# Will this change to a Trainium2 kernel pass its check?

The kernel runs 3 model parts in a row (gemma1b, dsv2, olmo1) on the 8 cores of one Trainium2 chip. It is written with Tile and Bass and kept as a source tree under src/, which a build step joins into one file. The check builds it, runs it in the instruction-level simulator with the race detector on, and compares the outputs with a reference. The source before the change passes.

## The change

~~~diff
--- a/src/dsv2/mlp.py
+++ b/src/dsv2/mlp.py
@@ -50,10 +50,11 @@
     e = k.banks.free[bank] = act_copy(k, out, y) if n % 2 else copy(k.dve, out, y)
     k.m["d_y part", g, n] = e
     if g and quad:
-        k.m["d_y", g, i] = [k.exchange.scatter(dst[:, :, i, :], src[:, :, i, :], "R p S c -> S p R c", after=[k.m["d_y part", g, n - 1], e])]
+        after = [k.m["d_y part", g, n - 1], e, k.m["y1T"]]
+        k.m["d_y", g, i] = [k.exchange.scatter(dst[:, :, i, :], src[:, :, i, :], "R p S c -> S p R c", after=after)]
 def send_first(k):
     src, dst, word = k.sb["d_y_src0"], k.sb["d_y_dst0"], "R p S i c -> S p R i c"
-    after = [*(k.m["d_y part", 0, n] for n in range(4)), k.m["xg", 1]]
+    after = [*(k.m["d_y part", 0, n] for n in range(4)), k.m["d_mix", 1]]
     sends = [k.exchange.scatter(dst[rows], src[rows], word, after=after) for rows in (slice(0, FIRST), slice(FIRST, 128))]
     k.m["d_y first"], k.m["d_y", 0, 0], k.m["d_y", 0, 1] = sends[0], sends, sends
 def _sums(k, g, bank, tokens, tiles):
--- a/src/dsv2/out.py
+++ b/src/dsv2/out.py
@@ -29,8 +29,7 @@
     dve.wait(t, k.m["gains"])
     by_tile = lambda a: a.rearrange("p (m t) -> p m t", m=2)
     a = k.banks.free[turn_bank] = tt(dve, by_tile(sb["xg_src"][:, g, 0:256]), by_tile(turned), over_tokens(k.g["d_m"], 128), ALU.mult)
-    before = [k.m["y0b", 2]] if g else []
-    k.m["xg", g] = k.exchange.gather(sb[f"xg{g}"].bitcast(I32)[:], sb["xg_src"].bitcast(I32)[:, g, :], "R p c -> S p R c", after=[a, k.m["x2 sums", g], *before])
+    k.m["xg", g] = k.exchange.gather(sb[f"xg{g}"].bitcast(I32)[:], sb["xg_src"].bitcast(I32)[:, g, :], "R p c -> S p R c", after=[a, k.m["x2 sums", g]])
     dve.wait(k.m["x2 sums", g])
     k.m["x2", g] = k.banks.free[bank] = copy(dve, sb["x2"][:, g, :], k.banks.acc(bank, 128, 256))
 def scales(k, g):
--- a/src/dsv2/plan.py
+++ b/src/dsv2/plan.py
@@ -19,8 +19,8 @@
     row("D", 0, ("lat_sq0", [128, 4, 128], BF), ("lat_r0", [128, 128], F32), ("d_prob0", [128, 2, 128], F32), ("d_probn0", [128, 2, 128], BF),
         ("d_probT0", [128, 2, 128], BF), ("d_v", [128, 2, 256], BF), ("d_mix0", [128, 8, 2, 128], BF))
     row("D", 8704, ("lat_sq1", [128, 4, 128], BF), ("lat_r1", [128, 128], F32), ("d_probn1", [128, 2, 256], BF), ("d_probT1", [128, 2, 256], BF))
-    row("D", 13280, ("d_mix1", [128, 8, 2, 128], BF))
-    row("D", 17376, ("xg1", [128, 8, 258], BF))
+    row("D", 13312, ("d_mix1", [128, 8, 2, 128], BF))
+    row("D", 49344, ("xg1", [128, 8, 258], BF))
     row("C", 41088, ("d_prob1", [128, 2, 256], F32))
     row("D", 27136, ("xg0", [128, 8, 258], BF), ("xg_src", [128, 2, 258], BF))
     row("D", 2560, ("x2_sq", [128, 2, 256], BF))
@@ -28,7 +28,6 @@
     row("D", 1024, ("d_a", [128, FF + PAD], BF))
     row("D", 3584, ("y1_tok", [128, 2, 256], BF), *((f"d_hid{g}", [128, 6, EACH], BF) for g in range(GROUPS)), ("x2b", [128, 2, 256], BF))
     row("D", 7680, ("y1f", [48, 256], BF))
-    row("D", 8704, *((f"d_y_src{g}", [128, 8, 2, EACH], BF) for g in range(GROUPS)))
-    for g, place_ in enumerate((21536, 32768)):
-        row("D", place_, (f"d_y_dst{g}", [128, 8, 2, EACH], BF))
+    for name, place_ in (("src0", 12800), ("src1", 17408), ("dst0", 8704), ("dst1", 32768)):
+        row("D", place_, (f"d_y_{name}", [128, 8, 2, EACH], BF))
 
--- a/src/olmo1/plan.py
+++ b/src/olmo1/plan.py
@@ -7,8 +7,8 @@
     row("A", 44160, ("y1T", [128, 8, 2, 48], BF))
     row("D", 46016, ("y1_first", [128, 2, 48], BF))
     row("D", 36864, ("o_v1", [128, 16, 128], BF))
-    at = row("D", 46272, ("o_v2", [128, 16, 128], BF), ("o_wo", [128, 16, 256], BF))
-    assert at == 58560
+    row("D", 21504, ("o_v2", [128, 16, 128], BF))
+    row("D", 50368, ("o_wo", [128, 16, 256], BF))
     at = row("D", 27168, ("o_e", [96, 128], F32), ("o_p", [96, 128], BF), ("o_pT", [128, 96], BF), ("o_qk", [128, 4, 48], BF),
              ("o_vT", [128, 96], F32), ("o_q", [128, 96], BF), ("o_qxk", [128, 96], F32))
     assert at <= 31232
--- a/src/phases/dsv2.py
+++ b/src/phases/dsv2.py
@@ -1,20 +1,20 @@
 from src.common import act_tables
+from src.common.warm import warm
 from src.dsv2 import attend, inputs, lift, mlp, out, project
 from src.gemma1b import finish
 from src.gemma1b import mlp as g_mlp
 from src.phases.mlp import late, late_gelu
 def stream_before(k):
     inputs.load_up(k, "gate", 0, after=[k.m["x1", 2], k.m["y_attn", 1]])
-    inputs.load_up(k, "gate", 4, after=k.m["y", 0].ready)
-    inputs.load_up(k, "gate", 8, 12, after=k.m["y", 1].ready)
+    inputs.load_up(k, "gate", 4, 8, after=k.m["y", 0].ready)
 def stream_behind(k, sent):
     if sent == "kvT":
         inputs.load_tiles(k, "w_o", 0, 16, k.m["kvT", 0].ready)
-        inputs.load_up(k, "up", 0, 4, after=k.m["w parts", 1].read)
-    elif sent == "d_mix":
-        inputs.load_up(k, "up", 8, 12, after=k.m["d_mix", 0].read)
+        inputs.load_up(k, "gate", 12)
+        inputs.load_up(k, "up", 0, 4, 8, after=k.m["w parts", 1].read)
     else:
-        inputs.load_down(k, k.m["xg", 0].read)
+        inputs.load_up(k, "up", 12, after=k.m["xg", 0].read)
+        inputs.load_down(k, ())
 def projections(k, g, banks):
     project.rotary(k, g, banks[0])
     for part, bank in zip((2, 0), banks[1:]):
@@ -35,6 +35,7 @@
     stream_behind(k, "kvT")
     late(k, 5)
     late(k, 6)
+    warm(k, 6, 2)
     lift.latent_squares(k, 0)
     for h, bank in ((0, 6), (1, 7)):
         lift.keys(k, 0, h, bank)
@@ -55,7 +56,6 @@
     project.query(k, 1, 1, banks[3])
     for h in (0, 1):
         attend.mix(k, 0, h, h)
-    stream_behind(k, "d_mix")
     take_projections(k, 1, banks, (7, 2))
     for g in (0, 1):
         finish.spread_rows(k, g)
@@ -63,6 +63,7 @@
     late_gelu(k)
 def second_half(k):
     out.seed(k, 0, 3)
+    warm(k, 8, 0)
     lift.latent_squares(k, 1)
     out.w_o(k, 0, 3)
     out.take(k, 0, 3)
--- a/src/phases/last.py
+++ b/src/phases/last.py
@@ -11,19 +11,18 @@
     mlp.hidden(k, 0, 0)
     for n in range(3):
         inputs.load_keys(k, n, k.m["up done", 2])
+    finish.start(k, 2, 6)
+    mlp.up(k, 0, 1, 0)
+    mlp.turn_hidden(k, 0, 0, True)
     out.w_o(k, 1, 4)
     out.take(k, 1, 4)
-    mlp.up(k, 0, 1, 0, 0, 8)
-    finish.start(k, 2, 6)
-    mlp.up(k, 0, 1, 0, 8)
-    mlp.turn_hidden(k, 0, 0, True)
     finish.late_scale(k, 6)
-    mlp.up(k, 0, 1, 1)
+    mlp.up(k, 0, 1, 1, 0, 4)
+    out.send(k, 1, 4, 5)
+    mlp.up(k, 0, 1, 1, 4)
     mlp.hidden(k, 0, 1)
     stream_for_olmo1(k)
     banks = (6, 7, 4, 5)
-    finish.late_end(k, 7)
-    out.send(k, 1, 4, 5)
     for n in (0, 1):
         mlp.down(k, 0, n, banks[n], (0,))
     mlp.turn_hidden(k, 0, 1, False)
@@ -32,6 +31,7 @@
     for n in range(4):
         mlp.down(k, 0, n, banks[n], (1,))
     mlp.send_first(k)
+    finish.late_end(k, 0)
 def stream_for_olmo1(k):
     for i in range(3):
         inputs.load_projection(k, i, [k.m["rows", "y0_0"], k.m["rows", "y0_1"], k.m["down 1", 2], k.m["seeded", 1]])
@@ -43,8 +43,7 @@
     project.prepare(k)
     finish.turn_rows(k, 2, (6, 7))
     for part in (4, 5):
-        inputs.load_values(k, part, k.m["y0 read"])
-    inputs.load_wo(k, k.m["d_mix", 1].read)
+        inputs.load_values(k, part, [k.m["y0 read"], k.m["y", 2].read])
     out.scales(k, 1)
     mlp.up(k, 1, 0, 0)
     mlp.up(k, 1, 0, 1)
@@ -55,6 +54,7 @@
     mlp.turn_hidden(k, 1, 0, True)
     mlp.up(k, 1, 1, 1)
     mlp.hidden(k, 1, 1)
+    inputs.load_wo(k, [k.m["d_up", 1, 1, 1], k.m["d_mix", 1].read])
     turn_keys(k, (4, 5), 0, 1)
     mlp.turn_hidden(k, 1, 1, True)
     turn_keys(k, (6, 7, 4, 5), 2, 3, 4, 5, 6, 7, 8)
~~~

## Review

The diff moves o_v2, xg1, d_mix1 and three of the four d_y tiles, writes the row of o_wo apart, and reorders loads and engine work. This look starts from the hunk of src/olmo1/plan.py: which tiles are placed there, and which rows share offsets with o_v2 at 21504 and o_wo at 50368?

~~~text
$ cat -n src/olmo1/plan.py | sed -n '1,60p'
1	from src.common.kit import BF, F32
2	def place(k):
3	    row = k.sb.row
4	    row("B", 0, ("o_kT", [128, 96, 128], BF), ("o_w", [128, 3, 16, 256], BF))
5	    at = row("C", 0, ("o_v0", [128, 64, 128], BF), ("o_c", [128, 16, 48], BF), ("o_sq", [128, 16, 48], BF), ("o_mix", [128, 8, 2, 48], BF))
6	    assert at <= 22656
7	    row("A", 44160, ("y1T", [128, 8, 2, 48], BF))
8	    row("D", 46016, ("y1_first", [128, 2, 48], BF))
9	    row("D", 36864, ("o_v1", [128, 16, 128], BF))
10	    at = row("D", 46272, ("o_v2", [128, 16, 128], BF), ("o_wo", [128, 16, 256], BF))
11	    assert at == 58560
12	    at = row("D", 27168, ("o_e", [96, 128], F32), ("o_p", [96, 128], BF), ("o_pT", [128, 96], BF), ("o_qk", [128, 4, 48], BF),
13	             ("o_vT", [128, 96], F32), ("o_q", [128, 96], BF), ("o_qxk", [128, 96], F32))
14	    assert at <= 31232
15	    row("D", 25632, ("o_cg", [128, 16, 48], BF))
16	    row("D", 31232, ("o_s", [128, 96], F32))
~~~

The diff also places xg1 at 49344, d_mix1 at 13312 and d_y tiles at 12800, 17408 and 8704. This look starts from the hunk of src/dsv2/plan.py: which tiles of that plan lie over those ranges?

~~~text
$ cat -n src/dsv2/plan.py | sed -n '1,60p'
1	from src.common.kit import BF, F32
2	from src.dsv2.config import EACH, FF, GROUPS, PAD
3	def place(k):
4	    row = k.sb.row
5	    row("C", 0, ("d_wq", [128, 9, 384], BF), ("d_wkv", [128, 9, 192], BF), ("d_lift", [128, 4, 512], BF), ("d_wo", [128, 16, 256], BF),
6	        ("d_down", [128, 6, 2048], BF))
7	    at = row("C", 24704, ("d_wq_raw", [128, 16, 384], BF), ("d_wkv_raw", [128, 16, 192], BF))
8	    assert at <= k.sb.at["d_down"] + 5 * 4096
9	    row("A", 0, ("d_gate", [128, 16 * FF], BF), ("d_up", [128, 16 * FF], BF))
10	    at = row("D", 43712, *((f"yr{h}", [128, 8, 11, 16], BF) for h in (0, 1)),
11	             *((f"kvT{h}", [128, 512], BF) for h in (0, 1)), *((f"kv_src{h}", [128, 64], BF) for h in (0, 1)),
12	             *((f"k_raw{h}", [128, 128], BF) for h in (0, 1)))
13	    at = row("D", at, ("qn", [128, 2, 256], BF), ("q_raw", [128, 256], BF), ("q_rot", [128, 256], BF), ("d_t1", [128, 128], F32),
14	        ("d_t2", [128, 128], F32), ("d_cosT", [128, 256], BF), ("d_sinT", [128, 256], BF), ("d_mix_src", [128, 2, 128], BF),
15	        ("k_rot", [128, 256], BF), ("kn", [128, 2, 256], BF), ("fold", [128, 384], F32))
16	    assert k.sb.at["fold"] == 58304 and at <= 60096
17	    row("D", 56768, ("fold2", [128, 384], F32))
18	    row("D", 60096, ("x2", [128, 2, 256], F32))
19	    row("D", 0, ("lat_sq0", [128, 4, 128], BF), ("lat_r0", [128, 128], F32), ("d_prob0", [128, 2, 128], F32), ("d_probn0", [128, 2, 128], BF),
20	        ("d_probT0", [128, 2, 128], BF), ("d_v", [128, 2, 256], BF), ("d_mix0", [128, 8, 2, 128], BF))
21	    row("D", 8704, ("lat_sq1", [128, 4, 128], BF), ("lat_r1", [128, 128], F32), ("d_probn1", [128, 2, 256], BF), ("d_probT1", [128, 2, 256], BF))
22	    row("D", 13280, ("d_mix1", [128, 8, 2, 128], BF))
23	    row("D", 17376, ("xg1", [128, 8, 258], BF))
24	    row("C", 41088, ("d_prob1", [128, 2, 256], F32))
25	    row("D", 27136, ("xg0", [128, 8, 258], BF), ("xg_src", [128, 2, 258], BF))
26	    row("D", 2560, ("x2_sq", [128, 2, 256], BF))
27	    row("D", 42176, ("d_th", [128, 384], F32))
28	    row("D", 1024, ("d_a", [128, FF + PAD], BF))
29	    row("D", 3584, ("y1_tok", [128, 2, 256], BF), *((f"d_hid{g}", [128, 6, EACH], BF) for g in range(GROUPS)), ("x2b", [128, 2, 256], BF))
30	    row("D", 7680, ("y1f", [48, 256], BF))
31	    row("D", 8704, *((f"d_y_src{g}", [128, 8, 2, EACH], BF) for g in range(GROUPS)))
32	    for g, place_ in enumerate((21536, 32768)):
33	        row("D", place_, (f"d_y_dst{g}", [128, 8, 2, EACH], BF))
~~~

With o_v2 being 16 x 128 x 2 = 4096 bytes it covers D 21504 to 25600. The new xg1 at 49344, 4128 bytes, ends at 53472 and so shares bytes with o_wo from 50368 and with kvT0, kvT1, kv_src, k_raw, qn and q_raw. The hazards are remote writes into xg1, dst0 and d_mix1 over old tiles, o_wo over xg1, o_v2 over unknown tiles, and queue order. Which other plans place tiles by row?

~~~text
$ grep -rnE 'row\(|EACH =|FIRST =|FIRST, |GROUPS' src
src/olmo1/plan.py:4:    row("B", 0, ("o_kT", [128, 96, 128], BF), ("o_w", [128, 3, 16, 256], BF))
src/olmo1/plan.py:5:    at = row("C", 0, ("o_v0", [128, 64, 128], BF), ("o_c", [128, 16, 48], BF), ("o_sq", [128, 16, 48], BF), ("o_mix", [128, 8, 2, 48], BF))
src/olmo1/plan.py:7:    row("A", 44160, ("y1T", [128, 8, 2, 48], BF))
src/olmo1/plan.py:8:    row("D", 46016, ("y1_first", [128, 2, 48], BF))
src/olmo1/plan.py:9:    row("D", 36864, ("o_v1", [128, 16, 128], BF))
src/olmo1/plan.py:10:    at = row("D", 46272, ("o_v2", [128, 16, 128], BF), ("o_wo", [128, 16, 256], BF))
src/olmo1/plan.py:12:    at = row("D", 27168, ("o_e", [96, 128], F32), ("o_p", [96, 128], BF), ("o_pT", [128, 96], BF), ("o_qk", [128, 4, 48], BF),
src/olmo1/plan.py:15:    row("D", 25632, ("o_cg", [128, 16, 48], BF))
src/olmo1/plan.py:16:    row("D", 31232, ("o_s", [128, 96], F32))
src/gemma1b/config.py:10:GROUPS, EACH = 3, 16
src/gemma1b/inputs.py:5:from src.gemma1b.config import FF, GROUPS, HIDDEN, KT, PAD, PARTS, WINDOW
src/gemma1b/inputs.py:20:def _by_row(k, name):
src/gemma1b/inputs.py:24:    batch.load(*_by_row(k, name))
src/gemma1b/inputs.py:27:    k.m[name] = k.stream.load(*_by_row(k, name), after)
src/gemma1b/inputs.py:35:    k.m["x48"] = [k.stream.load(x48[16 * g : 16 * g + 16, :], x[bass.ds(k.sp_pid * 16 + 128 * g, 16), :]) for g in range(GROUPS)]
src/gemma1b/plan.py:2:from src.gemma1b.config import EACH, FF, GROUPS, KT, OWN, PAD
src/gemma1b/plan.py:6:    row("A", 0, ("x_tok", [128, 3, 1152], BF), ("xT", [128, 9, 384], BF), ("w_k", [128, 9, 256], BF), ("w_v", [128, 9, 256], BF),
src/gemma1b/plan.py:9:    row("B", 0, ("w_gate", [128, KT * FF + PAD], BF), ("w_up", [128, KT * FF + PAD], BF), ("w_down", [128, 7, 1152], BF))
src/gemma1b/plan.py:10:    row("B", 24576, *((f"y0_side{g}", [128, KT, 128], BF) for g in (0, 1)))
src/gemma1b/plan.py:11:    row("D", 43712, ("y0_rows0", [128, 1152], BF))
src/gemma1b/plan.py:12:    row("D", 58560, ("y0_rows1", [128, 768], BF))
src/gemma1b/plan.py:13:    row("D", 59840, ("pairs", [128, 64], BF), ("pairs8", [64, 32], BF))
src/gemma1b/plan.py:15:    row("C", 22656, ("junk", [128, 3, 1152], BF), ("x48", [48, 1152], BF))
src/gemma1b/plan.py:16:    at = row("D", 0, ("mask", [128, 2, 384], BF), ("cos", [128, 3, 128], BF), ("sin", [128, 3, 128], BF), ("head_gains", [1, 512], BF),
src/gemma1b/plan.py:21:    at = row("D", at, ("mixT", [128, 2, 192], BF), ("cos_q", [128, 2, 128], BF), ("sin_q", [128, 2, 128], BF))
src/gemma1b/plan.py:23:    at = row("D", 32768, ("xo", [128, KT, OWN], BF), ("x1", [128, KT, OWN], F32), ("nsq", [128, KT, OWN], BF), ("yg", [128, KT, OWN], F32))
src/gemma1b/plan.py:24:    for g in range(GROUPS):
src/gemma1b/plan.py:25:        at = row("D", at, (f"h_src{g}", [128, KT, EACH], BF), (f"yr_src{g}", [128, KT + 2, EACH], BF))
src/gemma1b/plan.py:26:    at = row("D", at, ("y0_tok", [16, 1152], BF))
src/gemma1b/plan.py:28:    for g in range(GROUPS):
src/gemma1b/plan.py:29:        row("D", BLOCK * g + 4096, (f"y_src{g}", [128, 1152], BF), (f"y_dst{g}", [128, 1152], BF))
src/gemma1b/plan.py:30:    row("D", BLOCK * 2, ("hT2", [128, 8, KT, EACH], BF), ("hid2", [128, 7, 128], BF), ("gate2", [128, 7, 128], BF))
src/gemma1b/plan.py:31:    at = row("D", 43712, *((f"hT{g}", [128, 8, KT, EACH], BF) for g in (0, 1)), *((f"hid{g}", [128, 7, 128], BF) for g in (0, 1)),
src/common/arena.py:28:    def row(self, zone, at, *items):
src/dsv2/config.py:8:GROUPS, EACH = 2, 128
src/dsv2/mlp.py:5:FIRST = 48
src/dsv2/mlp.py:57:    sends = [k.exchange.scatter(dst[rows], src[rows], word, after=after) for rows in (slice(0, FIRST), slice(FIRST, 128))]
src/dsv2/mlp.py:68:    y, t = _sums(k, 0, bank, FIRST, (0, 1))
src/dsv2/mlp.py:70:    a = k.banks.free[bank] = tt(k.dve, sb["y1f"][:], y, sb["x2"][0:FIRST, 0, :], ALU.add)
src/dsv2/mlp.py:73:        t = turn(k, k.banks.turn(turn_bank, 128, FIRST, FIRST * m), sb["y1f"][:, 128 * m : 128 * m + 128], k.c["ident"][0:FIRST, 0:FIRST], mark=m == 1)
(61 lines in all)
~~~

This look follows the out.py hunk, where the y0b wait is dropped from the xg gather: what do the gather and the read of xg1 in out.py wait for?

~~~text
$ cat -n src/dsv2/out.py | sed -n '1,60p'
1	import concourse.bass as bass
2	from src.common.kit import ACT, ALU, F32, I32, X
3	from src.common.norms import over_tokens
4	from src.common.ops import activate, copy, mm, stt, ts, tt, turn
5	from src.dsv2.config import EPS, YT
6	def seed(k, g, bank):
7	    sb, x2 = k.sb, k.banks.acc(bank, 128, 256)
8	    k.pe.wait(k.m["y0 side", g], k.m["ones"], k.banks.free[bank])
9	    mm(k, x2, sb["ones"][:], sb["zero"][:].to_broadcast([128, 256]), True, False)
10	    for m in (0, 1):
11	        y = sb[f"y0_side{g}"][:, bass.ds((k.pe_pid * 2 + m) % YT, 1), :].rearrange("p o t -> p (o t)")
12	        k.m["seeded", g] = mm(k, x2[:, 128 * m : 128 * m + 128], y, k.c["ident"], False, False, mark=m == 1)
13	def w_o(k, g, bank):
14	    sb, x2 = k.sb, k.banks.acc(bank, 128, 256)
15	    k.pe.wait(k.m["d_mix", g], k.m["loaded", "d_wo"])
16	    for j in range(16):
17	        k.m["d_out", g] = mm(k, x2, sb[f"d_mix{g}"][:, j // 2, j % 2, :], sb["d_wo"][:, j, :], False, j == 15, mark=j == 15)
18	def take(k, g, bank):
19	    sb, dve, x2 = k.sb, k.dve, k.banks.acc(bank, 128, 256)
20	    dve.wait(k.m["d_out", g])
21	    a = k.m["x2b", g] = copy(dve, sb["x2b"][:, g, :], x2)
22	    k.act.wait(a)
23	    k.m["x2 sums", g] = activate(k, sb["x2_sq"][:, g, :], x2, ACT.Square, accum=sb["xg_src"].bitcast(F32)[:, g, 128:129])
24	def send(k, g, bank, turn_bank):
25	    sb, dve, turned = k.sb, k.dve, k.banks.turn(turn_bank, 128, 256)
26	    k.pe.wait(k.m["x2b", g], k.banks.free[turn_bank])
27	    for m in (0, 1):
28	        t = turn(k, turned[:, 128 * m : 128 * m + 128], sb["x2b"][:, g, 128 * m : 128 * m + 128], k.c["ident"], mark=m == 1)
29	    dve.wait(t, k.m["gains"])
30	    by_tile = lambda a: a.rearrange("p (m t) -> p m t", m=2)
31	    a = k.banks.free[turn_bank] = tt(dve, by_tile(sb["xg_src"][:, g, 0:256]), by_tile(turned), over_tokens(k.g["d_m"], 128), ALU.mult)
32	    before = [k.m["y0b", 2]] if g else []
33	    k.m["xg", g] = k.exchange.gather(sb[f"xg{g}"].bitcast(I32)[:], sb["xg_src"].bitcast(I32)[:, g, :], "R p c -> S p R c", after=[a, k.m["x2 sums", g], *before])
34	    dve.wait(k.m["x2 sums", g])
35	    k.m["x2", g] = k.banks.free[bank] = copy(dve, sb["x2"][:, g, :], k.banks.acc(bank, 128, 256))
36	def scales(k, g):
37	    sb = k.sb
38	    total, half, square = (sb.tiny(f"x2_{n}{g}", [128, 1], F32)[:] for n in ("total", "half", "square"))
39	    k.dve.wait(k.m["xg", g])
40	    parts = sb[f"xg{g}"].bitcast(F32)[:, :, 128:129].rearrange("p r c -> p c r")
41	    a = k.dve.done(k.nc.vector.tensor_reduce(out=total, in_=parts, axis=X, op=ALU.add))
42	    k.dve.wait(a)
43	    a = ts(k.dve, total, total, 4.0 / 2048, ALU.mult, 4 * EPS, ALU.add)
44	    k.pool.wait(a, k.pool.last)
45	    a = k.m["x2_half", g] = tt(k.pool, half, total, sb["minus_half"][:], ALU.pow)
46	    k.dve.wait(a)
47	    k.m["x2_square", g] = stt(k.dve, square, half, 2.0, half, ALU.mult, ALU.mult)
~~~

This look follows the last.py hunks, which move out.w_o, out.take, out.send, finish.start, late_end and load_wo: what stands in order around the moved calls?

~~~text
$ cat -n src/phases/last.py | sed -n '1,80p'
1	from src.common.warm import warm
2	from src.dsv2 import mlp, out
3	from src.gemma1b import finish
4	from src.olmo1 import attend, inputs, project
5	from src.olmo1 import out as o_out
6	from src.phases.keys import turn_keys
7	def first_group(k):
8	    out.scales(k, 0)
9	    mlp.up(k, 0, 0, 0)
10	    mlp.up(k, 0, 0, 1)
11	    mlp.hidden(k, 0, 0)
12	    for n in range(3):
13	        inputs.load_keys(k, n, k.m["up done", 2])
14	    out.w_o(k, 1, 4)
15	    out.take(k, 1, 4)
16	    mlp.up(k, 0, 1, 0, 0, 8)
17	    finish.start(k, 2, 6)
18	    mlp.up(k, 0, 1, 0, 8)
19	    mlp.turn_hidden(k, 0, 0, True)
20	    finish.late_scale(k, 6)
21	    mlp.up(k, 0, 1, 1)
22	    mlp.hidden(k, 0, 1)
23	    stream_for_olmo1(k)
24	    banks = (6, 7, 4, 5)
25	    finish.late_end(k, 7)
26	    out.send(k, 1, 4, 5)
27	    for n in (0, 1):
28	        mlp.down(k, 0, n, banks[n], (0,))
29	    mlp.turn_hidden(k, 0, 1, False)
30	    for n in (2, 3):
31	        mlp.down(k, 0, n, banks[n], (0,))
32	    for n in range(4):
33	        mlp.down(k, 0, n, banks[n], (1,))
34	    mlp.send_first(k)
35	def stream_for_olmo1(k):
36	    for i in range(3):
37	        inputs.load_projection(k, i, [k.m["rows", "y0_0"], k.m["rows", "y0_1"], k.m["down 1", 2], k.m["seeded", 1]])
38	    for part in (0, 1):
39	        inputs.load_values(k, part, [k.m["query", 1, 1], k.m["kn", 1, 1], k.m["d_v", 1]])
40	    for part in (2, 3):
41	        inputs.load_values(k, part, k.m["d_out", 1])
42	def second_group(k):
43	    project.prepare(k)
44	    finish.turn_rows(k, 2, (6, 7))
45	    for part in (4, 5):
46	        inputs.load_values(k, part, k.m["y0 read"])
47	    inputs.load_wo(k, k.m["d_mix", 1].read)
48	    out.scales(k, 1)
49	    mlp.up(k, 1, 0, 0)
50	    mlp.up(k, 1, 0, 1)
51	    mlp.hidden(k, 1, 0)
52	    mlp.first_rows(k, 7, 6)
53	    project.send(k)
54	    mlp.up(k, 1, 1, 0)
55	    mlp.turn_hidden(k, 1, 0, True)
56	    mlp.up(k, 1, 1, 1)
57	    mlp.hidden(k, 1, 1)
58	    turn_keys(k, (4, 5), 0, 1)
59	    mlp.turn_hidden(k, 1, 1, True)
60	    turn_keys(k, (6, 7, 4, 5), 2, 3, 4, 5, 6, 7, 8)
61	    mlp.rows(k, 0, 6)
62	def olmo1(k):
63	    project.center(k, 4)
64	    turn_keys(k, (7, 5), 9, 10, on_act=True)
65	    project.token_scales(k, 4)
66	    mlp.down(k, 1, 0, 0)
67	    project.project(k, 5)
68	    project.spread_scales(k, 4)
69	    mlp.down(k, 1, 1, 1)
70	    project.rotate(k, 4, 5)
71	    turn_keys(k, (7,), 11)
72	    mlp.down(k, 1, 2, 2)
73	    for name in ("y0_0", "y0_1", "y0_2"):
74	        k.finished.output(k.sp, name)
75	    attend.scores(k, 0, 96, 4)
76	    attend.turn_scores(k, 4, 5, 6)
77	    attend.softmax(k, 5, 6)
78	    mlp.down(k, 1, 3, 3)
79	    attend.turn_probs(k, 5, 6)
80	    attend.mix(k, 0, 4)
~~~

out.py 36 to 47 shows that scales also reads xg1 on DVE, and last.py 47 that load_wo waits for d_mix 1 read; as o_wo now shares bytes with xg1, its load has to follow the readers of xg1. Does a done mark of d_up 1 1 1 order both the PE reads and the DVE read of scales, and what do first_rows, hidden and send_first read and write?

~~~text
$ cat -n src/dsv2/mlp.py | sed -n '1,80p'
1	from src.common.kit import ACT, ALU
2	from src.common.ops import act_copy, activate, copy, mm, stt, tt, turn
3	from src.dsv2.config import FF, PAD, PARTS
4	BANKS = ((0, 2), (1, 3))
5	FIRST = 48
6	def pad_hidden(k):
7	    k.pool.wait(k.m["d_prob", 0, 0], k.m["d_prob", 0, 1])
8	    k.m["d_zeros"] = k.pool.done(k.nc.gpsimd.memset(k.sb["d_a"][:, FF : FF + PAD], 0.0))
9	def up(k, g, part, which, k0=0, k1=16):
10	    sb, w, bank, (h0, n) = k.sb, ("d_gate", "d_up")[which], BANKS[part][which], PARTS[part]
11	    k.pe.wait(k.m[w], k.m["xg", g], k.banks.free[bank] if k0 == 0 else None)
12	    for kt in range(k0, k1):
13	        t = mm(k, k.banks.acc(bank, 128, n), sb[f"xg{g}"][:, kt // 2, 128 * (kt % 2) : 128 * (kt % 2) + 128],
14	               sb[w][:, FF * kt + h0 : FF * kt + h0 + n], kt == 0, kt == 15, mark=kt == k1 - 1)
15	    k.m["d_up", g, part, which] = t
16	def hidden(k, g, part):
17	    sb, (gate, up_), (h0, n) = k.sb, BANKS[part], PARTS[part]
18	    a, th = sb["d_a"][:, h0 : h0 + n], sb["d_th"][:, 0:n]
19	    k.act.wait(k.m["d_up", g, part, 0], k.m["x2_half", g], k.m.get("d_th free"))
20	    t = activate(k, th, k.banks.acc(gate, 128, n), ACT.Tanh, scale=sb[f"x2_half{g}"][:])
21	    k.dve.wait(t, k.m["turned", 0, part] if g else None)
22	    s = k.banks.free[gate] = k.m["d_th free"] = stt(k.dve, a, th, 1.0, k.banks.acc(gate, 128, n), ALU.add, ALU.mult)
23	    k.dve.wait(s, k.m["d_up", g, part, 1], k.m["x2_square", g])
24	    k.m["d_hid rows", g, part] = k.banks.free[up_] = stt(k.dve, a, k.banks.acc(up_, 128, n), sb[f"x2_square{g}"][:], a, ALU.mult, ALU.mult)
25	def turn_hidden(k, g, part, on_act):
26	    sb, bank = k.sb, BANKS[part][0]
27	    k.pe.wait(k.m["d_hid rows", g, part], k.m["d_zeros"], k.banks.free[bank])
28	    for j in range(3):
29	        at = 128 * (3 * part + j)
30	        t = turn(k, k.banks.turn(bank, 128, 128, 128 * j), sb["d_a"][:, at : at + 128], k.c["ident"], mark=j == 2)
31	    k.m["turned", g, part] = t
32	    out, src = sb[f"d_hid{g}"][:, 3 * part : 3 * part + 3, :], k.banks.turn(bank, 128, 384).rearrange("p (j t) -> p j t", j=3)
33	    lane = k.act if on_act else k.dve
34	    lane.wait(t)
35	    k.m["d_hid", g, part] = k.banks.free[bank] = act_copy(k, out, src) if on_act else copy(k.dve, out, src)
36	def down(k, g, n, bank, parts=(0, 1)):
37	    sb, (i, quad) = k.sb, divmod(n, 2)
38	    y = k.banks.acc(bank, 128, 512).rearrange("p (s c) -> p s c", s=4)
39	    k.pe.wait(k.m["d_down"], k.banks.free[bank] if parts[0] == 0 else None)
40	    for part in parts:
41	        k.pe.wait(k.m["d_hid", g, part])
42	        for j in range(3 * part, 3 * part + 3):
43	            w = sb["d_down"][:, j, :].rearrange("p (s i c) -> p i s c", s=8, i=2)[:, i, 4 * quad : 4 * quad + 4, :]
44	            t = mm(k, y, sb[f"d_hid{g}"][:, j, :], w, j == 0, j == 5, mark=j == 3 * part + 2)
45	    if parts[-1] == 0:
46	        return
47	    src, dst = sb[f"d_y_src{g}"], sb[f"d_y_dst{g}"]
48	    lane, out = (k.dve, k.act)[n % 2], src[:, 4 * quad : 4 * quad + 4, i, :]
49	    lane.wait(t)
50	    e = k.banks.free[bank] = act_copy(k, out, y) if n % 2 else copy(k.dve, out, y)
51	    k.m["d_y part", g, n] = e
52	    if g and quad:
53	        k.m["d_y", g, i] = [k.exchange.scatter(dst[:, :, i, :], src[:, :, i, :], "R p S c -> S p R c", after=[k.m["d_y part", g, n - 1], e])]
54	def send_first(k):
55	    src, dst, word = k.sb["d_y_src0"], k.sb["d_y_dst0"], "R p S i c -> S p R i c"
56	    after = [*(k.m["d_y part", 0, n] for n in range(4)), k.m["xg", 1]]
57	    sends = [k.exchange.scatter(dst[rows], src[rows], word, after=after) for rows in (slice(0, FIRST), slice(FIRST, 128))]
58	    k.m["d_y first"], k.m["d_y", 0, 0], k.m["d_y", 0, 1] = sends[0], sends, sends
59	def _sums(k, g, bank, tokens, tiles):
60	    count = tiles[-1] + 1 - tiles[0]
61	    y = k.banks.acc(bank, tokens, 128 * count)
62	    for r in range(8):
63	        t = mm(k, y, k.c["ident"][0:tokens, 0:tokens], k.sb[f"d_y_dst{g}"][0:tokens, r, tiles[0] : tiles[-1] + 1, :], r == 0, r == 7, mark=r == 7)
64	    return y, t
65	def first_rows(k, bank, turn_bank):
66	    sb = k.sb
67	    k.pe.wait(k.m["d_y first"], k.banks.free[bank])
68	    y, t = _sums(k, 0, bank, FIRST, (0, 1))
69	    k.dve.wait(t, k.m["x2", 0])
70	    a = k.banks.free[bank] = tt(k.dve, sb["y1f"][:], y, sb["x2"][0:FIRST, 0, :], ALU.add)
71	    k.pe.wait(a, k.banks.free[turn_bank])
72	    for m in (0, 1):
73	        t = turn(k, k.banks.turn(turn_bank, 128, FIRST, FIRST * m), sb["y1f"][:, 128 * m : 128 * m + 128], k.c["ident"][0:FIRST, 0:FIRST], mark=m == 1)
74	    k.dve.wait(t)
75	    k.m["y1 first"] = k.banks.free[turn_bank] = copy(k.dve, sb["y1_first"][:], k.banks.turn(turn_bank, 128, 2 * FIRST).rearrange("p (m t) -> p m t", m=2))
76	def rows(k, g, bank, tiles=(0, 1)):
77	    sb, cols = k.sb, slice(128 * tiles[0], 128 * tiles[-1] + 128)
78	    k.pe.wait([k.m["d_y", g, i] for i in tiles], k.banks.free[bank])
79	    y, t = _sums(k, g, bank, 128, tiles)
80	    k.dve.wait(t, k.m["x2", g])
~~~

The grep listed D rows at 0, 32768, BLOCK * g + 4096 and BLOCK * 2 in src/gemma1b/plan.py. This look asks which of these tiles lie under o_v2 at 21504, d_mix1 at 13312, xg1 at 49344 and the d_y tiles.

~~~text
$ cat -n src/gemma1b/plan.py | sed -n '1,45p'
1	from src.common.kit import BF, F32
2	from src.gemma1b.config import EACH, FF, GROUPS, KT, OWN, PAD
3	BLOCK = 8704
4	def place(k):
5	    row = k.sb.row
6	    row("A", 0, ("x_tok", [128, 3, 1152], BF), ("xT", [128, 9, 384], BF), ("w_k", [128, 9, 256], BF), ("w_v", [128, 9, 256], BF),
7	        ("w_q", [128, 9, 256], BF), ("w_o", [128, 2, 1152], BF),
8	        *((f"w_{way}{a}", [128 - 64 * a, 1152], BF) for way in ("src", "dst") for a in (0, 1)))
9	    row("B", 0, ("w_gate", [128, KT * FF + PAD], BF), ("w_up", [128, KT * FF + PAD], BF), ("w_down", [128, 7, 1152], BF))
10	    row("B", 24576, *((f"y0_side{g}", [128, KT, 128], BF) for g in (0, 1)))
11	    row("D", 43712, ("y0_rows0", [128, 1152], BF))
12	    row("D", 58560, ("y0_rows1", [128, 768], BF))
13	    row("D", 59840, ("pairs", [128, 64], BF), ("pairs8", [64, 32], BF))
14	    k.sb.tiny("y0_rows2", [128, 384], BF)
15	    row("C", 22656, ("junk", [128, 3, 1152], BF), ("x48", [48, 1152], BF))
16	    at = row("D", 0, ("mask", [128, 2, 384], BF), ("cos", [128, 3, 128], BF), ("sin", [128, 3, 128], BF), ("head_gains", [1, 512], BF),
17	             ("ck", [128, 3, 256], F32), ("sk", [128, 3, 256], F32), ("cq", [128, 2, 256], F32), ("sq", [128, 2, 256], F32),
18	             ("kT", [128, 2, 384], BF), ("qT", [128, 2, 192], BF), ("v", [128, 3, 256], BF), ("t1", [128, 2, 256], F32),
19	             ("t2", [128, 2, 256], F32), ("kr", [128, 3, 256], BF), ("prob", [128, 2, 384], F32), ("probn", [128, 2, 384], BF),
20	             ("probT", [128, 3, 192], BF))
21	    at = row("D", at, ("mixT", [128, 2, 192], BF), ("cos_q", [128, 2, 128], BF), ("sin_q", [128, 2, 128], BF))
22	    assert at <= 32768
23	    at = row("D", 32768, ("xo", [128, KT, OWN], BF), ("x1", [128, KT, OWN], F32), ("nsq", [128, KT, OWN], BF), ("yg", [128, KT, OWN], F32))
24	    for g in range(GROUPS):
25	        at = row("D", at, (f"h_src{g}", [128, KT, EACH], BF), (f"yr_src{g}", [128, KT + 2, EACH], BF))
26	    at = row("D", at, ("y0_tok", [16, 1152], BF))
27	    assert at <= 43712
28	    for g in range(GROUPS):
29	        row("D", BLOCK * g + 4096, (f"y_src{g}", [128, 1152], BF), (f"y_dst{g}", [128, 1152], BF))
30	    row("D", BLOCK * 2, ("hT2", [128, 8, KT, EACH], BF), ("hid2", [128, 7, 128], BF), ("gate2", [128, 7, 128], BF))
31	    at = row("D", 43712, *((f"hT{g}", [128, 8, KT, EACH], BF) for g in (0, 1)), *((f"hid{g}", [128, 7, 128], BF) for g in (0, 1)),
32	             ("act1", [128, 2, 128], BF))
33	    assert at <= 58304
~~~

The last.py hunks move finish.start, late_end and out.send. This look follows the finish calls and the dropped wait on y0b 2: what sets y0b, y0 read and rows, and which banks and tiles do they use?

~~~text
$ cat -n src/gemma1b/finish.py | sed -n '1,80p'
1	from src.common.kit import ALU, F32, I32
2	from src.common.norms import over_tiles, pooled_end, pooled_start, squares, token_scale
3	from src.common.ops import act_copy, copy, tt, turn
4	from src.gemma1b.config import D, EACH, KT
5	from src.gemma1b.mlp import total
6	from src.gemma1b.out import norm_end, norm_room, norm_start, own
7	def start(k, g, bank):
8	    y, ready = total(k, g, bank)
9	    k.banks.free[bank] = norm_start(k, g, y, ready, k.g["g_m2"])
10	def y0_of(k, g):
11	    return k.sb[f"yr_src{g}"][:, 0:9, :]
12	def end(k, g, bank):
13	    sb, y = k.sb, y0_of(k, g)
14	    a = norm_end(k, g, bank)
15	    k.dve.wait(a)
16	    sq, yg = norm_room(k, g)
17	    k.m["y0b", g] = tt(k.dve, y, yg, sb["x1"][:, :, own(g)], ALU.add)
18	    k.m["y0 sq", g] = squares(k, y, k.m["y0b", g], sq)
19	def late_scale(k, bank):
20	    k.m["late scale"] = pooled_start(k, norm_room(k, 2)[0], k.m["norm sq", 2], k.sb["n_total"][:], D, bank)
21	def late_end(k, bank):
22	    sb, yg = k.sb, norm_room(k, 2)[1]
23	    scale, t = pooled_end(k, sb["n_total"][:], k.m["late scale"], bank)
24	    k.dve.wait(k.m["norm gained", 2], t)
25	    a = k.banks.free[bank] = tt(k.dve, yg, yg, over_tiles(scale, KT), ALU.mult)
26	    k.dve.wait(a)
27	    k.m["y0b", 2] = tt(k.dve, y0_of(k, 2), yg, sb["x1"][:, :, own(2)], ALU.add)
28	def send(k, g, bank):
29	    sb, src = k.sb, k.sb[f"yr_src{g}"]
30	    ones = [sb["twos"][:] if kt < 7 else sb["ones"][:] for kt in range(KT)]
31	    ready = [k.m["y0 sq", g], k.m["twos"]]
32	    scale = src.bitcast(F32)[:].rearrange("p a b -> p (a b)")[:, 72:88]
33	    a = token_scale(k, norm_room(k, g)[0], ready, scale, 2048, bank, ones)
34	    k.m["yr", g] = k.exchange.gather(sb[f"yr{g}"].bitcast(I32)[:].rearrange("p r a b -> p r (a b)"), src.bitcast(I32)[:].rearrange("p a b -> p (a b)"),
35	                                      "R p f -> S p R f", after=[a, k.m["y0b", g]])
36	def _turn(k, n, src, outs, banks):
37	    done = []
38	    for b, k0, k1, out in ((banks[0], 0, 6, outs[0]), (banks[1], 6, 9, outs[1])):
39	        k.pe.wait(k.banks.free[b])
40	        for kt in range(k0, k1):
41	            t = turn(k, k.banks.turn(b, n, 128, 128 * (kt - k0)), src[:, kt, :], k.c["ident"], mark=kt == k1 - 1)
42	        k.act.wait(t)
43	        e = k.banks.free[b] = act_copy(k, out, k.banks.turn(b, n, 128 * (k1 - k0)))
44	        done.append(e)
45	    return done
46	def spread_rows(k, g):
47	    k.pool.wait(k.m["yr", g], k.m["up done", 2], k.pool.last)
48	    out = k.sb[f"y0_side{g}"][:].rearrange("p k (r t) -> p r k t", r=8)
49	    k.m["y0 side", g] = copy(k.pool, out, k.sb[f"yr{g}"][:, :, 0:9, :])
50	def turn_all_rows(k, g, banks):
51	    sb = k.sb
52	    k.pe.wait(k.m["y0 side", g])
53	    k.act.wait(k.m["y0 side", g], k.m["k_rot", 1], k.m["q_rot", 1])
54	    outs = (sb["y0_rows1"][:], sb["y0_rows2"][:]) if g else (sb["y0_rows0"][:, 0:768], sb["y0_rows0"][:, 768:1152])
55	    k.m["rows", f"y0_{g}"] = _turn(k, 128, sb[f"y0_side{g}"], outs, banks)
56	def turn_rows(k, g, banks):
57	    sb = k.sb
58	    k.pe.wait(k.m["y0b", g])
59	    done = _turn(k, EACH, y0_of(k, g), (sb["y0_tok"][:, 0:768], sb["y0_tok"][:, 768:1152]), banks)
60	    k.m["rows", "y0_2"] = k.exchange.gather(k.rows["y0_2"][:, :, :], sb["y0_tok"][:], after=done)
61	    k.m["y0 read"] = k.m["rows", "y0_2"].read
~~~

o_v2 covers y_src2 (21504 to 23808), which y 2 read guards, and part of y_dst2, read before y0b 2 and y0 read. The loads of gate and up, and warm on banks 2 and 0, are still open. This look follows load_up: which destinations and waits does it have?

~~~text
$ cat -n src/dsv2/inputs.py | sed -n '1,80p'
1	import concourse.bass as bass
2	from src.common.consts import Batch
3	from src.common.kit import BF
4	from src.common.stream import tiles
5	from src.dsv2.config import FF, HIDDEN
6	def load_small(k):
7	    batch = Batch(k, k.pool, "dsv2_small")
8	    for name in ("cos", "sin"):
9	        batch.load(k.sb.tiny(f"d_{name}", [128, 2, 32], BF)[:], k.ins[f"dsv2_{name}"].rearrange("(i p) c -> p i c", p=128))
10	    k.m["dsv2_small"] = batch.mark()
11	def load_kv(k, after=()):
12	    kv, raw = tiles(k.ins["dsv2_w_kv"], 0, 16), k.sb["d_wkv_raw"]
13	    k.m["d_wkv_raw"] = [k.stream.load(raw[:, :, 0:128], kv[:, :, bass.ds((k.sp_pid // 2) * 128, 128)], after),
14	                        k.stream.load(raw[:, :, 128:192], kv[:, :, 512:576])]
15	def load_tiles(k, name, k0, k1, after=()):
16	    out = {"w_q": "d_wq_raw", "w_lift": "d_lift", "w_o": "d_wo"}[name]
17	    k.m.setdefault(("loaded", out), []).append(k.stream.load(k.sb[out][:, k0:k1, :], tiles(k.ins[f"dsv2_{name}"], k0, k1), after))
18	def load_up(k, name, *starts, after=()):
19	    for k0 in starts:
20	        out = k.sb[f"d_{name}"][:, FF * k0 : FF * (k0 + 4)].rearrange("p (k c) -> p k c", c=FF)
21	        k.m.setdefault(f"d_{name}", []).append(k.stream.load(out, tiles(k.ins[f"dsv2_w_{name}"], k0, k0 + 4), after))
22	def zero_down(k):
23	    for rows in (slice(32, 64), slice(64, 128)):
24	        k.pool.wait(k.pool.last)
25	        k.m["d_down zeros"] = k.pool.done(k.nc.gpsimd.memset(k.sb["d_down"][rows, 5, :], 0.0))
26	def load_down(k, after):
27	    for j in range(6):
28	        rows = 128 if j < 5 else HIDDEN[5][1]
29	        src = k.ins["dsv2_w_down"][128 * j : 128 * j + rows, :]
30	        ready = [after, k.m["folded"], k.m["d_down zeros"], k.m["d_prob", 1, 1] if j == 4 else None]
31	        k.m.setdefault("d_down", []).append(k.stream.load(k.sb["d_down"][0:rows, j, :], src, ready, run=1024))
~~~

This look follows the added warm calls of src/phases/dsv2.py: which calls stand around them and which work holds PSUM banks 2 and 0 there?

~~~text
$ cat -n src/phases/dsv2.py | sed -n '1,80p'
1	from src.common import act_tables
2	from src.dsv2 import attend, inputs, lift, mlp, out, project
3	from src.gemma1b import finish
4	from src.gemma1b import mlp as g_mlp
5	from src.phases.mlp import late, late_gelu
6	def stream_before(k):
7	    inputs.load_up(k, "gate", 0, after=[k.m["x1", 2], k.m["y_attn", 1]])
8	    inputs.load_up(k, "gate", 4, after=k.m["y", 0].ready)
9	    inputs.load_up(k, "gate", 8, 12, after=k.m["y", 1].ready)
10	def stream_behind(k, sent):
11	    if sent == "kvT":
12	        inputs.load_tiles(k, "w_o", 0, 16, k.m["kvT", 0].ready)
13	        inputs.load_up(k, "up", 0, 4, after=k.m["w parts", 1].read)
14	    elif sent == "d_mix":
15	        inputs.load_up(k, "up", 8, 12, after=k.m["d_mix", 0].read)
16	    else:
17	        inputs.load_down(k, k.m["xg", 0].read)
18	def projections(k, g, banks):
19	    project.rotary(k, g, banks[0])
20	    for part, bank in zip((2, 0), banks[1:]):
21	        project.query(k, g, part, bank)
22	def take_projections(k, g, banks, rotate_banks):
23	    project.take_rotary(k, g, banks[0])
24	    for part, bank in zip((2, 0, 1), banks[1:]):
25	        project.take_query(k, g, part, bank)
26	    project.rotate_keys(k, g, rotate_banks[0])
27	    project.rotate_queries(k, g, rotate_banks[1])
28	def first_half(k):
29	    banks = (5, 6, 7, 0)
30	    project.latents(k, 0, 4)
31	    project.send_latents(k, 0, 4)
32	    projections(k, 0, banks)
33	    project.query(k, 0, 1, banks[3])
34	    take_projections(k, 0, banks, (4, 5))
35	    stream_behind(k, "kvT")
36	    late(k, 5)
37	    late(k, 6)
38	    lift.latent_squares(k, 0)
39	    for h, bank in ((0, 6), (1, 7)):
40	        lift.keys(k, 0, h, bank)
41	    lift.latent_scales(k, 0, 4)
42	    lift.values(k, 0, 5)
43	    for h, bank in ((0, 6), (1, 7)):
44	        lift.scale_keys(k, 0, h, bank)
45	    for h in (0, 1):
46	        attend.scores(k, 0, h, h)
47	    project.latents(k, 1, 2)
48	    attend.exps(k, 0, (0, 1))
49	    project.send_latents(k, 1, 2)
50	    attend.probs(k, 0)
51	    banks = (3, 4, 5, 6)
52	    projections(k, 1, banks)
53	    for h, bank in ((0, 7), (1, 2)):
54	        attend.turn_probs(k, 0, h, bank)
55	    project.query(k, 1, 1, banks[3])
56	    for h in (0, 1):
57	        attend.mix(k, 0, h, h)
58	    stream_behind(k, "d_mix")
59	    take_projections(k, 1, banks, (7, 2))
60	    for g in (0, 1):
61	        finish.spread_rows(k, g)
62	    mlp.pad_hidden(k)
63	    late_gelu(k)
64	def second_half(k):
65	    out.seed(k, 0, 3)
66	    lift.latent_squares(k, 1)
67	    out.w_o(k, 0, 3)
68	    out.take(k, 0, 3)
69	    for h, bank in ((0, 4), (1, 5)):
70	        lift.keys(k, 1, h, bank)
71	    out.send(k, 0, 3, 2)
72	    lift.latent_scales(k, 1, 6)
73	    lift.values(k, 1, 7)
74	    for h, bank in ((0, 4), (1, 5)):
75	        lift.scale_keys(k, 1, h, bank)
76	    for h in (0, 1):
77	        attend.scores(k, 1, h, h)
78	    attend.exps(k, 1, (0, 1))
79	    attend.probs(k, 1)
80	    stream_behind(k, "xg")
~~~

The added warm calls take a count and a bank. This look asks where warm, the exchange wrappers, and the users of y1T, y 0 to 2, and d_mix marks are written across src.

~~~text
$ grep -rnE 'warm\(|def (warm|gather|scatter|load|pooled_start|pooled_end)|k\.m\["(y|y1T|d_mix|kvT|y0b)"|"y1T"|x_tok|w_src|w_dst|w parts' src
src/olmo1/inputs.py:4:def load_keys(k, n, after=(), ahead=None):
src/olmo1/inputs.py:8:def load_projection(k, i, after, ahead=None):
src/olmo1/inputs.py:11:def load_values(k, part, after=(), ahead=None):
src/olmo1/inputs.py:15:def load_wo(k, after):
src/olmo1/project.py:14:    k.m["y1T"] = k.exchange.gather(k.sb["y1T"][:].rearrange("p r m t -> p r (m t)"), k.sb["y1_first"][:].rearrange("p m t -> p (m t)"), "R p f -> S p R f",
src/olmo1/project.py:17:    sb, y = k.sb, k.sb["y1T"][:].rearrange("p r m t -> p (r m) t")
src/olmo1/project.py:18:    mean, t = column_sums(k, bank, [y[:, j, :] for j in range(16)], sb["over2048"][:], [k.m["y1T"], k.m["over2048"]])
src/olmo1/project.py:19:    k.dve.wait(k.m["y1T"], t)
src/olmo1/plan.py:7:    row("A", 44160, ("y1T", [128, 8, 2, 48], BF))
src/gemma1b/inputs.py:12:def load_x(k, *tiles_):
src/gemma1b/inputs.py:16:        batch.load(k.sb["x_tok"][:, i, :], x[:, i, :])
src/gemma1b/inputs.py:18:def load_last_x(k):
src/gemma1b/inputs.py:19:    k.m["x"].append(k.stream.load(k.sb["x_tok"][:, 2, :], k.ins["gemma1b_x"][256:384, :]))
src/gemma1b/inputs.py:22:def load_first(k, name):
src/gemma1b/inputs.py:26:def load_qkv(k, name, after=()):
src/gemma1b/inputs.py:28:def load_tables(k):
src/gemma1b/inputs.py:33:def load_x48(k):
src/gemma1b/inputs.py:36:def load_out(k):
src/gemma1b/inputs.py:38:def load_up(k, name, part, k0, k1, after=(), ahead=None):
src/gemma1b/inputs.py:42:def load_down(k, k0, k1, after=()):
src/gemma1b/inputs.py:51:def load_head_gains(k):
src/gemma1b/inputs.py:56:def load_own(k):
src/gemma1b/inputs.py:63:def load_mask(k):
src/gemma1b/mlp.py:55:        k.m["y", g] = k.exchange.scatter(sb[f"y_dst{g}"][:], src[:], "R (S t) c -> S (R t) c", after=[k.m["y part", g, i] for i in range(3)])
src/gemma1b/mlp.py:58:    k.pe.wait(k.m["y", g], k.m["sum8"], k.banks.free[bank])
src/gemma1b/turn_x.py:12:        t = turn(k, k.banks.turn(b, 128, 128, 128 * i), k.sb["x_tok"][:, i, bass.ds(kt, 128, step=KT)], k.c["ident"], mark=i == 1)
src/gemma1b/turn_x.py:24:        k.m["rest", n] = turn(k, k.banks.turn(bank, 128, 128, 128 * (kt - 4 * n)), k.sb["x_tok"][:, 2, bass.ds(kt, 128, step=KT)],
src/gemma1b/turn_x.py:40:    k.m["x_ssq", i] = activate(k, sb["junk"][:, i, :], sb["x_tok"][:, i, :], ACT.Square, accum=sb["x_ssq"][:, i : i + 1])
src/gemma1b/plan.py:6:    row("A", 0, ("x_tok", [128, 3, 1152], BF), ("xT", [128, 9, 384], BF), ("w_k", [128, 9, 256], BF), ("w_v", [128, 9, 256], BF),
src/gemma1b/finish.py:17:    k.m["y0b", g] = tt(k.dve, y, yg, sb["x1"][:, :, own(g)], ALU.add)
src/gemma1b/finish.py:18:    k.m["y0 sq", g] = squares(k, y, k.m["y0b", g], sq)
src/gemma1b/finish.py:27:    k.m["y0b", 2] = tt(k.dve, y0_of(k, 2), yg, sb["x1"][:, :, own(2)], ALU.add)
src/gemma1b/finish.py:35:                                      "R p f -> S p R f", after=[a, k.m["y0b", g]])
src/gemma1b/finish.py:58:    k.pe.wait(k.m["y0b", g])
src/gemma1b/out.py:7:    sb, n, src = k.sb, ROWS[a], k.sb[f"w_src{a}"]
src/gemma1b/out.py:19:    k.m["w parts", a] = k.exchange.scatter(sb[f"w_dst{a}"][:], src[:], "R (S q) c -> S (R q) c", after=parts)
src/gemma1b/out.py:21:    k.pe.wait(k.m["w parts", a], k.m["heads16"], k.m["heads8"], k.banks.free[bank])
src/gemma1b/out.py:25:        t = mm(k, out[:, m], k.sb[f"w_dst{a}"][:, 128 * m : 128 * m + 128], k.sb["heads8" if a else "heads16"][:], True, True, mark=m == KT - 1)
src/phases/last.py:47:    inputs.load_wo(k, k.m["d_mix", 1].read)
src/phases/last.py:83:    warm(k, 3, 4)
(78 lines in all)
~~~

The lines showed attend.mix 0 on banks 0 and 1 in first_half, before second_half; load_down is now handed an empty tuple, which it puts inside a list. Body lines of warm were not shown. Which lines of src/common tell whether warm waits for its bank to be free, whether a wait flattens nested lists, and whether pooled_start and pooled_end release their banks?

~~~text
$ grep -rnE 'free\[|def (warm|wait|flat|_flat|pooled_start|pooled_end|load|gather|scatter|marks)|isinstance|warm\.py|\.wait\(|range\(n\)|range\(count\)|n_total|, bank' src/common
src/common/finished.py:8:        lane.wait(self.k.m["rows", name])
src/common/warm.py:2:def warm(k, n, bank):
src/common/warm.py:3:    k.pe.wait(k.m["ones"], k.banks.free[bank])
src/common/warm.py:5:    for _ in range(n):
src/common/warm.py:7:    k.banks.free[bank] = t
src/common/stream.py:9:    def load(self, out, in_, after=(), run=None, ahead=None):
src/common/stream.py:11:        sp.wait(after)
src/common/stream.py:15:            sp.wait(Mark(self.ring[slot], 16 * turn))
src/common/stream.py:17:            sp.wait(self.issued[-ahead])
src/common/lanes.py:14:    def wait(self, *marks):
src/common/lanes.py:22:def flat(marks):
src/common/lanes.py:26:        if isinstance(m, (list, tuple)):
src/common/consts.py:27:    def load(self, out, in_):
src/common/consts.py:32:def load_ident(k):
src/common/consts.py:37:def load_gain(k):
src/common/consts.py:41:def load_tables(k):
src/common/consts.py:56:    k.dve.wait(k.m["g_a raw"])
src/common/consts.py:58:    k.dve.wait(k.m["ident"])
src/common/consts.py:62:    k.dve.wait(k.m["ident"])
src/common/consts.py:66:        k.dve.wait(a)
src/common/consts.py:73:def load_gains(k):
src/common/consts.py:80:def load_rotation(k):
src/common/consts.py:87:def turn_gains(k, bank):
src/common/consts.py:90:    k.pe.wait(k.m["ident"], k.m["consts2"], k.banks.free[bank])
src/common/consts.py:93:    k.dve.wait(t)
src/common/consts.py:95:    k.m["gains"] = k.banks.free[bank] = copy(k.dve, g[:, 27:rows], src[:, 27:rows])
src/common/ops.py:23:    k.act.wait(t)
src/common/exchange.py:10:        pool.wait(after)
src/common/exchange.py:25:    def gather(self, out, in_, word=None, after=()):
src/common/exchange.py:27:    def scatter(self, out, in_, word, after=()):
src/common/softmax.py:11:        k.dve.wait(ready)
src/common/softmax.py:14:        k.dve.wait(maxima[i])
src/common/softmax.py:18:        k.act.wait(maxima[i])
src/common/softmax.py:24:        k.dve.wait(reads[i])
src/common/softmax.py:27:        k.dve.wait(a)
src/common/norms.py:7:def column_sums(k, bank, pieces, ones, ready, first=0):
src/common/norms.py:10:    k.pe.wait(ready, k.banks.free[bank])
src/common/norms.py:12:        one = ones[i] if isinstance(ones, (list, tuple)) else ones
src/common/norms.py:16:    k.act.wait(ready)
src/common/norms.py:18:def token_scale(k, sq, ready, scale, dim, bank, ones=None):
(50 lines in all)
~~~

The last result showed that warm waits for ones and its bank's free mark and sets that mark again, and that a flat function tests for lists and tuples, which likely drops the empty tuple of load_down. The body of pooled_end was not shown, so bank 0 in late_end stays open. Does the changed kernel pass the check?

## Verdict

1. xg1 moves to D 49344-53472 over kvT, kv_src, k_raw, qn and part of q_raw. A sender needs d_out 1, hence d_mix 1 (out.py 15), which likely needs each peer's group 1 attention finished. That replaces y0b 2.
2. o_wo 50368-58560 now shares bytes with xg1. load_wo waits for d_up 1 1 1; turn_hidden(1, 0), earlier on PE, waits for d_hid rows, which needs x2_square 1 (mlp.py 23, 27), so the scales read is ordered too.
3. o_v2 21504-25600 covers y_src2, guarded by y 2 read, and part of y_dst2, whose sum precedes y0b 2 and y0 read.
4. dst0 8704-12800 covers lat_sq1 to d_probT1 (end 12288); send_first waits for d_mix 1. src0 12800-16896 covers part of d_mix1 (13312-17408), read by w_o earlier on PE.
5. dst1 32768-36864 covers xo, x1, nsq and part of yg. Without y0b 2 on xg 1 this weighs most. The new y1T wait covers it: turn_rows waits for y0b 2 on PE (finish.py 58) before first_rows feeds y1_first, on each core.
6. Gate 12 has no wait of its own; the earlier stream load waits for x1 2, since sp waits in order (stream.py 11). Up 8 now has w parts 1 read as its wait, in place of d_mix 0 read.
7. warm waits for its bank (warm.py 3). Still open, weighed small: pooled_end on bank 0 and the body of attend.mix. No hazard is seen to fire.

Forecast: passes.

## The check

~~~text
tile_stack_gemma1b_dsv2_olmo1.py: 46 modules, 1939 lines
Relative error of output 0 in the simulator: 5.175e-03
Relative error of output 1 in the simulator: 6.796e-03
Relative error of output 2 in the simulator: 7.738e-03
1 passed
~~~

## What the pass rests on

The changed kernel passed with errors from 5.175e-03 to 7.738e-03. The new place of xg1 under o_wo makes the wait of load_wo a candidate. This look follows load_wo: is d_up 1 1 1 its wait towards xg1, or is there another one inside?

~~~text
$ cat -n src/olmo1/inputs.py | sed -n '1,24p'
1	from src.common.stream import tiles
2	def _slots(cache, first, count):
3	    return cache[first // 2 : (first + count) // 2].rearrange("b h s e -> s (b h) e")
4	def load_keys(k, n, after=(), ahead=None):
5	    rows = k.ins["olmo1_k_past"][16 * n : 16 * n + 16].rearrange("b h s e -> (b h s) e").rearrange("(g p i) e -> p g (i e)", p=128, i=8)
6	    out = k.sb["o_kT"][:, 32 * n : 32 * n + 32, :].rearrange("p (g i) e -> p g (i e)", g=4)
7	    k.m["keys", n] = k.stream.pieces([(out[:, g, :], rows[:, g, :]) for g in range(4)], after, run=1024, ahead=ahead)
8	def load_projection(k, i, after, ahead=None):
9	    w = k.ins[f"olmo1_w_{'qkv'[i]}"]
10	    k.m["o_w", i] = k.stream.pieces([(k.sb["o_w"][:, i, k0 : k0 + 4], tiles(w, k0, k0 + 4)) for k0 in range(0, 16, 4)], after, ahead=ahead)
11	def load_values(k, part, after=(), ahead=None):
12	    out = k.sb["o_v0"][:, 16 * part : 16 * part + 16, :] if part < 4 else k.sb[f"o_v{part - 3}"][:]
13	    src = _slots(k.ins["olmo1_v_past"], 16 * part, 16)
14	    k.m["o_v", part] = k.stream.pieces([(out[:, i : i + 8, :], src[:, i : i + 8, :]) for i in (0, 8)], after, ahead=ahead)
15	def load_wo(k, after):
16	    k.m["o_wo"] = k.stream.load(k.sb["o_wo"][:], tiles(k.ins["olmo1_w_o"], 0, 16), after)
~~~

stream.py lines 11 to 17 printed three waits of sp before a load. This look asks what the ring and issued waits order, and whether they could also hold the o_wo load behind the readers of xg1.

~~~text
$ cat -n src/common/stream.py | sed -n '1,34p'
1	from src.common.lanes import Mark
2	def tiles(dram, k0, k1, p=128):
3	    return dram[p * k0 : p * k1, :].rearrange("(k p) c -> p k c", p=p)
4	class Stream:
5	    def __init__(self, k, depth=16):
6	        self.k, self.depth, self.count = k, depth, 0
7	        self.ring = [k.tc.alloc_semaphore(f"stream{i}") for i in range(depth)]
8	        self.issued = []
9	    def load(self, out, in_, after=(), run=None, ahead=None):
10	        sp = self.k.sp
11	        sp.wait(after)
12	        turn, slot = divmod(self.count, self.depth)
13	        self.count += 1
14	        if turn:
15	            sp.wait(Mark(self.ring[slot], 16 * turn))
16	        if ahead:
17	            sp.wait(self.issued[-ahead])
18	        sp.eng.dma_start(out=out, in_=in_, **({"max_dma_last_dim": run} if run else {})).then_inc(self.ring[slot], 16)
19	        self.issued.append(Mark(self.ring[slot], 16 * (turn + 1)))
20	        return self.issued[-1]
21	    def pieces(self, pairs, after=(), run=None, ahead=None):
22	        return [self.load(out, in_, after, run, ahead) for out, in_ in pairs]
~~~

A wait of sp for anything behind group 1 between load_values and load_wo would also order o_wo. This look asks which lines of src let sp wait or load.

~~~text
$ grep -rnE 'sp\.wait|k\.sp\b|finished\.output|load_wo|"d_up", 1' src
src/olmo1/inputs.py:15:def load_wo(k, after):
src/phases/last.py:57:    inputs.load_wo(k, [k.m["d_up", 1, 1, 1], k.m["d_mix", 1].read])
src/phases/last.py:74:        k.finished.output(k.sp, name)
src/schedule.py:10:        k.finished.output(k.act, name)
src/common/finished.py:4:        self.lanes = (k.pe, k.act, k.dve, k.pool, k.sp)
src/common/stream.py:10:        sp = self.k.sp
src/common/stream.py:11:        sp.wait(after)
src/common/stream.py:15:            sp.wait(Mark(self.ring[slot], 16 * turn))
src/common/stream.py:17:            sp.wait(self.issued[-ahead])
~~~

load_wo hands its list straight to one load, and stream.py 11 to 17 showed that sp otherwise waits for old ring loads. The grep listed one call of load_wo, at last.py 57, with d_up 1 1 1 and d_mix 1 read. Does the check report a race on xg1 when d_up 1 1 1 is taken out of that list?

The mark d_up 1 1 1 in src/phases/last.py line 57 keeps the o_wo load, D 50368 to 58560, behind the group 1 reads of xg1, D 49344 to 53472. Without it sp waits for y0 read, y 2 read, ring slots and d_mix 1 read, none of which follows mlp.up on PE or scales on DVE for group 1. The load can then overwrite xg1, or meet its remote writes, with nothing ordering them. The kernel should fail with a data race on the shared bytes.

~~~diff
--- a/src/phases/last.py
+++ b/src/phases/last.py
@@ -54,7 +54,7 @@
     mlp.turn_hidden(k, 1, 0, True)
     mlp.up(k, 1, 1, 1)
     mlp.hidden(k, 1, 1)
-    inputs.load_wo(k, [k.m["d_up", 1, 1, 1], k.m["d_mix", 1].read])
+    inputs.load_wo(k, k.m["d_mix", 1].read)
     turn_keys(k, (4, 5), 0, 1)
     mlp.turn_hidden(k, 1, 1, True)
     turn_keys(k, (6, 7, 4, 5), 2, 3, 4, 5, 6, 7, 8)
~~~

The build should succeed and the run should stop with a RaceCondition between the o_wo load and an access to xg1 in the D range 50368 to 53472; if the content check comes first, a conflicting read of xg1 is likely named.

~~~text
tile_stack_gemma1b_dsv2_olmo1.py: 46 modules, 1939 lines
E   concourse.bass_interp.WorkerRaceCondition: Worker process crashed during simulation: 1 (exit code 1), 2 (exit code 1), 3 (exit code 1), 4 (exit code 1), 5 (exit code 1), 6 (exit code 1), 7 (exit code 1), 8 (exit code 1)
E   Worker 1 raised bass_rust.RaceCondition: Multi-core race on timed_kernel/xg1_203: prior op issued by core 0, current op issued by core 4 (detected on core 0)
E   WRITE(timed_kernel/xg1_203) without proper synchronization with prior op WRITE(timed_kernel/o_wo_229) that updates stream8 to 80, but this WRITE only waited on stream8 >= 32. The prior op is SDMA packets on HWDGE queue of SP (qSPDynamicHW) engines 0,1,2,3,4,5,6,7,8,9,10,11,12,13,14,15 (#72 on engine 0).
E   Prior Instruction I-2721 :  SP DMACopy wait:S[stream8]>=64 out=[dt.bfloat16@timed_kernel/o_wo_229_set:[[4096, 128], [256, 16], [1, 256]]] in=[dt.bfloat16@olmo1_w_o_set:[[1024, 32], [32768, 16], [1, 1024]]] queue=qSPDynamicHW mode=Copy oob_is_err=True cce_op=AluOpType.bypass single_packet=False dst_dge_shape=(262144, 4, 512, 16, 1048576, 32, 0, 1) ant_dge_precooked=False  update:S[stream8]+=16 layer=timed_kernel
E   Current Instruction I-2444 :  PL RemoteDMABroadcastHostgenTriggerAnt wait:S[lane_act]>=145 out=[dt.int32@timed_kernel/xg1_203_set:[[1032, 128], [1, 1032]]] in=[dt.int32@timed_kernel/xg_src_206_set+129:[[258, 128], [1, 129]]] contiguous_bytes=516 remote_sem=168 remote_sem_name=arrived16 local_sem_update=SyncUpdate(sync_type='semaphore', id=169, ant_name='read16', update_mode='sem-add-imm', update_value=16, update_reg=None) src_stride_d=0 src_stride_i=262144 src_stride_j=0 dst_stride_s=516 dst_stride_i=262144 dst_stride_j=0 dim_i=128 dim_j=1 dst_shared=False cce=0 cce_dtype=0 replica_group_size=8 port_peer_only=False  layer=timed_kernel
E   Prior WRITE AP: PhysicalAccessPattern(ap=[[16384, 32], [256, 16], [4096, 4], [1, 256]], offset=0, dtype=dt.bfloat16, dynamic_ap_info=None, memref='timed_kernel/o_wo_229', memsetref='timed_kernel/o_wo_229_set', shape_register=None, bass_ap=None)
E   Current WRITE AP: PhysicalAccessPattern(ap=[[1032, 128], [1, 129]], offset=516, dtype=dt.int32, dynamic_ap_info=None, memref='timed_kernel/xg1_203', memsetref='timed_kernel/xg1_203_set', shape_register=None, bass_ap=None)
E   Shadow view of prior WRITE:1604
E   Shadow view of current WRITE:1605
E   Prior Instruction Traceback:
E     File "test_sim_stack_gemma1b_dsv2_olmo1.py", line 1161, in test_tile_stack_gemma1b_dsv2_olmo1
E       _rtest()
E     File "test_sim_stack_gemma1b_dsv2_olmo1.py", line 867, in test_tile_stack_gemma1b_dsv2_olmo1
E       _ret = tile_stack_gemma1b_dsv2_olmo1_kernel(tc, ins, outs)
E     File "src/main.py:26, in tile_stack_gemma1b_dsv2_olmo1_kernel
E       schedule__run(k)
E     File "src/schedule.py:7, in schedule__run
E       phases_last__dsv2_mlp_and_olmo1(k)
E     File "src/phases/last.py:88, in phases_last__dsv2_mlp_and_olmo1
E       phases_last__second_group(k)
E     File "src/phases/last.py:57, in phases_last__second_group
E       olmo1_inputs__load_wo(k, k.m["d_mix", 1].read)
E     File "src/olmo1/inputs.py:16, in olmo1_inputs__load_wo
E       k.m["o_wo"] = k.stream.load(k.sb["o_wo"][:], common_stream__tiles(k.ins["olmo1_w_o"], 0, 16), after)
E     File "src/common/stream.py:18, in load
E       sp.eng.dma_start(out=out, in_=in_, **({"max_dma_last_dim": run} if run else {})).then_inc(self.ring[slot], 16)
E   Current Instruction Traceback:
E     File "test_sim_stack_gemma1b_dsv2_olmo1.py", line 1161, in test_tile_stack_gemma1b_dsv2_olmo1
E       _rtest()
E     File "test_sim_stack_gemma1b_dsv2_olmo1.py", line 867, in test_tile_stack_gemma1b_dsv2_olmo1
E       _ret = tile_stack_gemma1b_dsv2_olmo1_kernel(tc, ins, outs)
E     File "src/main.py:26, in tile_stack_gemma1b_dsv2_olmo1_kernel
E       schedule__run(k)
E     File "src/schedule.py:7, in schedule__run
E       phases_last__dsv2_mlp_and_olmo1(k)
E     File "src/phases/last.py:87, in phases_last__dsv2_mlp_and_olmo1
E       phases_last__first_group(k)
E     File "src/phases/last.py:21, in phases_last__first_group
E       dsv2_out__send(k, 1, 4, 5)
E     File "src/dsv2/out.py:32, in dsv2_out__send
...
E       trigger = pool.eng.remote_dma_broadcast_einops(out, in_, remote_sem=arrived, local_sem=read, **word)
E     File "concourse/bass.py", line 830, in remote_dma_broadcast_einops
E   (The other workers' errors are in this exception's `raised`, and on stderr.)
1 failed
~~~

## Why

In src/dsv2/plan.py the change moves xg1 to D 49344-53472, where it shares bytes with o_wo, which stays at D 50368. In src/phases/last.py load_wo therefore waits for d_up 1 1 1 besides d_mix 1 read, and mlp.up waits for xg 1 on PE before that mark. With the mark taken out, the run ended in a RaceCondition, detected on core 0, between the SP write of o_wo and the remote write into xg1 issued by core 4. The runs isolate this wait, not the other moved tiles, the dropped y0b 2 or the added y1T wait. In these runs the load of o_wo over xg1 held with a wait on the last PE reads of xg1 and raced without it; before the change, with the two tiles apart, d_mix 1 read sufficed.

Read before the verdict: src/olmo1/plan.py:1-60, src/dsv2/plan.py:1-60, src/dsv2/out.py:1-60, src/phases/last.py:1-80, src/dsv2/mlp.py:1-80, src/gemma1b/plan.py:1-45, src/gemma1b/finish.py:1-80, src/dsv2/inputs.py:1-80, src/phases/dsv2.py:1-80.
